# Will this change to a Trainium2 kernel pass its check?

The kernel runs 3 model parts in a row (loftr, wavlm, wan) on the 8 cores of one Trainium2 chip. It is written with Tile and Bass and kept as a source tree under src/, which a build step joins into one file. The check builds it, runs it in the instruction-level simulator with the race detector on, and compares the outputs with a reference. The source before the change passes.

## The change

~~~diff
--- a/src/common/banks.py
+++ b/src/common/banks.py
@@ -21,7 +21,7 @@
     FOLD, ROWS = 2, 3
 class Wan:
     MEM_TURNED = (0, 1, 2)
-    MOD, SLOT_BIAS, TABLES = 7, 5, (4, 5)
+    MOD, SLOT_BIAS, TABLES = 6, 5, (4, 5)
     SUM, SQUARES = 6, 7
     PROJECTED = (0, 1, 2, 3)
     KEY_SQUARES, QUERY_SQUARES = 4, 5
--- a/src/wan/cross.py
+++ b/src/wan/cross.py
@@ -6,12 +6,13 @@
 from src.wan.crosskv import pieces
 from src.wan.output import halves, quarters, tiles
 ALU = mybir.AluOpType
-def cross(h, k, t):
+def cross(h, k, t, q, keys):
     have = []
     nc, pe, act, dve = h.nc, h.pe, h.act, h.dve
-    pe.wait(dve, dve.n)
-    pe.wait(act, act.n)
+    pe.wait(dve, q)
     def score(pair, out):
+        if pair % 2 == 0:
+            pe.wait(*keys[pair // 2])
         for hh in range(2):
             ins = nc.tensor.matmul(
                 out, lhsT=t["n_q2p"][:, pair, 2 * hh : 2 * hh + 2, :], rhs=t["n_k2T"][:, 2 * pair + hh, :],
--- a/src/wan/crosskv.py
+++ b/src/wan/crosskv.py
@@ -48,6 +48,7 @@
         ins = nc.vector.tensor_scalar(_rows(t, tt), _rows(t, tt), t["n_r2"][:, tt : tt + 1], None, ALU.mult)
     return dve.up(ins)
 def turn_keys(h, k, t, banks, normed):
+    have = []
     nc, pe, act, dve = h.nc, h.pe, h.act, h.dve
     vecs = k["vecs2"]
     pe.wait(dve, normed)
@@ -71,5 +72,6 @@
                 ins = nc.scalar.activation(out, src, ACT.Copy, scale=g)
             else:
                 ins = nc.vector.tensor_scalar(out, src, g, None, ALU.mult)
-        lane.up(ins)
+        have.append((lane, lane.up(ins)))
+    return have
 
--- a/src/wan/layer.py
+++ b/src/wan/layer.py
@@ -14,8 +14,8 @@
 def modulation(h, k, t, part):
     with h.section(f"wan_mod{part}"):
         mod.columns(h, k, t, h.bank[Wan.MOD], part)
-        h.pe.holds(*_names(t, f"wmod{part}", "sc"), h.bank[7])
-        h.dve.holds(t[f"n_msend{part}"], k["vecs2"], h.bank[7])
+        h.pe.holds(*_names(t, f"wmod{part}", "sc"), h.bank[Wan.MOD])
+        h.dve.holds(t[f"n_msend{part}"], k["vecs2"], h.bank[Wan.MOD])
 def keep_warm(h, k, count, bank=7):
     with h.section("warm"):
         warm(h, k, h.bank[bank], count)
@@ -85,9 +85,9 @@
     with h.section("wan_tokens"):
         x2b = output.output(h, k, t, w["w_y"][:, :, :])
         normed = crosskv.normal_keys(h, k, t)
-        queries.queries(h, k, t, x2b)
-        crosskv.turn_keys(h, k, t, [h.bank[b] for b in Wan.KEYS_TURNED], normed)
-        cmix = cross.cross(h, k, t)
+        q = queries.queries(h, k, t, x2b)
+        keys = crosskv.turn_keys(h, k, t, [h.bank[b] for b in Wan.KEYS_TURNED], normed)
+        cmix = cross.cross(h, k, t, q, keys)
         x3b = cross.cross_output(h, k, t, cmix)
         norm.second_norm(h, k, t, x3b)
         h.table(GELU)
~~~

## Review

The diff moves Wan.MOD from bank 7 to bank 6 and narrows the waits at the start of cross. This read asks which bank numbers src/common/banks.py gives to each stage, and which of them share bank 6 or bank 7.

~~~text
$ cat -n src/common/banks.py | sed -n '1,60p'
1	class Loftr:
2	    TOKENS = 0
3	    SUM, SQUARES = 1, 2
4	    KEYS, VALUES, QUERIES = 3, (4, 5), 6
5	    KEYS_TURNED, VECTORS = 7, 7
6	    STATES = (0, 1, 2, 3)
7	    BEFORE = (0, 1)
8	    INSIDE, LATE_VECTORS = (4, 5), 6
9	    MIX, MIX_TURNED = (2, 3), 4
10	    OUTPUT = 5
11	    SOURCES = (3, 4)
12	    UP, DOWN = (6, 7), 0
13	    ROWS = 1
14	    SPARE = 3
15	    SPARE_LATE = 1
16	class Wavlm:
17	    KEYS, VALUES, QUERIES = 2, (3, 4), 5
18	    SCORES, TURNED, MIX = (0, 1, 2), (3, 4), (0, 1)
19	    VECTORS, SPARE = 7, 7
20	    OUTPUT, SUM, SQUARES, SPARE_NORM = 2, 6, 7, 2
21	    FOLD, ROWS = 2, 3
22	class Wan:
23	    MEM_TURNED = (0, 1, 2)
24	    MOD, SLOT_BIAS, TABLES = 7, 5, (4, 5)
25	    SUM, SQUARES = 6, 7
26	    PROJECTED = (0, 1, 2, 3)
27	    KEY_SQUARES, QUERY_SQUARES = 4, 5
28	    VALUES = (6, 7)
29	    KEY_SCALE, QUERY_SCALE = 6, 7
30	    SCORES, PROBS_TURNED = (0, 1, 2, 3, 4, 5), (6, 7)
31	    MIX_A, MIX_B, SPARE = 0, 1, 0
32	    OUTPUT, SPARE_OUTPUT = (2, 3), 5
33	    QUERIES, QUERY_SUM = (5, 6), 7
34	    KEYS_TURNED = (3, 4, 2)
35	    CROSS_SCORES, CROSS_TURNED, CROSS_MIX, SPARE_CROSS = (0, 1, 2), (3, 4), (0, 1), 7
36	    SPARE_NORM = 5
37	    FOLD, ROWS = (0, 1), (2, 3)
~~~

banks.py line 24 gives MOD bank 7, and lines 25, 28, 29, 30 and 33 put SUM, VALUES, KEY_SCALE, PROBS_TURNED and QUERIES on bank 6. This read asks how src/wan/layer.py defines modulation and the other stages.

~~~text
$ cat -n src/wan/layer.py | sed -n '1,80p'
1	from src.common.banks import Wan
2	from src.common import ffn
3	from src.common.lanes import GELU
4	from src.common.warm import warm
5	from src.wan import close, cross, crosskv, mod, norm, output, qkv, queries, rope, selfatt
6	from src.wan.config import B_UP, KA, KB, QA, QB, UP_ROWS, UP_TILES
7	def _names(t, *ns):
8	    return [t["n_" + n] for n in ns]
9	def cond(h, k, t):
10	    with h.section("wan_cond"):
11	        mod.silu(h, k, t)
12	        h.act.holds(t["n_mods"], k["vecs"])
13	        h.dve.holds(*_names(t, "sc", "mods"), k["vecs"])
14	def modulation(h, k, t, part):
15	    with h.section(f"wan_mod{part}"):
16	        mod.columns(h, k, t, h.bank[Wan.MOD], part)
17	        h.pe.holds(*_names(t, f"wmod{part}", "sc"), h.bank[7])
18	        h.dve.holds(t[f"n_msend{part}"], k["vecs2"], h.bank[7])
19	def keep_warm(h, k, count, bank=7):
20	    with h.section("warm"):
21	        warm(h, k, h.bank[bank], count)
22	        h.pe.holds(k["ident"], h.bank[bank])
23	def mem_columns(h, k, t):
24	    with h.section("wan_mem"):
25	        crosskv.turn_mem(h, k, t, [h.bank[b] for b in Wan.MEM_TURNED])
26	        h.pe.holds(*_names(t, "mem", "memT"), k["ident"], *h.bank[0:3])
27	        h.act.holds(t["n_memT"], h.bank[1])
28	        h.dve.holds(t["n_memT"], h.bank[0], h.bank[2])
29	def spread(h, k, t):
30	    with h.section("wan_spread"):
31	        mod.slot_bias(h, k, t, h.bank[Wan.SLOT_BIAS], mod.spread(h, t, 0))
32	        h.pe.holds(*_names(t, "raw", "mod0"), h.bank[5])
33	        h.dve.holds(*_names(t, "mod0", "modg0", "mods", "bslot", "btmp"), k["vecs2"], k["percore"], h.bank[5])
34	def spread_rest(h, t):
35	    with h.section("wan_spread_rest"):
36	        mod.spread(h, t, 1)
37	        h.dve.holds(*_names(t, "modg1", "mods"))
38	def fold(h, t, rows):
39	    with h.section("wan_fold"):
40	        mod.fold(h, t, rows)
41	        h.act.holds(*_names(t, "raw", "mods", "junk32"))
42	        h.dve.holds(*_names(t, "raw", "mods", "wf", "junk32"))
43	def rope_tables(h, k, t):
44	    with h.section("wan_tables"):
45	        rope.tables(h, k, t, [h.bank[b] for b in Wan.TABLES])
46	        h.pe.holds(t["n_dup"], k["ident"], *h.bank[4:6])
47	        h.act.holds(t["n_cs"], h.bank[5])
48	        h.dve.holds(*_names(t, "csn", "dup", "cs"), h.bank[4])
49	def input_norm(h, k, t, w):
50	    with h.section("wan_input"):
51	        norm.input_norm(h, k, t, w, lambda i: None)
52	        h.pe.holds(w["w_y"], w["w_sq"], k["ones"], *h.bank[6:8])
53	        h.act.holds(w["w_c"], w["w_sq"], w["w_rs"], h.bank[7])
54	        h.dve.holds(w["w_y"], w["w_c"], w["w_rs"], t["n_wn"], *h.bank[6:8])
55	def queries_keys(h, k, t):
56	    with h.section("wan_qk"):
57	        qkv.project(h, k, t)
58	        h.pe.holds(*_names(t, "ng", "wf", "sqr"), k["cols"], *h.bank[0:6])
59	        h.act.holds(*_names(t, "sqr", "bslot"), *h.bank[0:6])
60	        h.dve.holds(*_names(t, "kq", "bslot"), k["vecs2"], *h.bank[0:6])
61	def values_rope(h, k, t):
62	    with h.section("wan_rope"):
63	        done = []
64	        for i, slot in enumerate((KA, KB, QA, QB)):
65	            done.append(rope.rotate(
66	                h, k, t, at=qkv.AT[slot], n=qkv.WIDTH[slot], bank=h.bank[Wan.PROJECTED[i]], buffer=i % 2, free=done[i - 2] if i > 1 else 0,
67	                table=512 if slot == QB else 0))
68	        qkv.values(h, t)
69	        h.pe.holds(*_names(t, "ng", "wf", "kq"), k["swap"], *h.bank[0:4], *h.bank[6:8])
70	        h.act.holds(t["n_v"], *h.bank[6:8])
71	        h.dve.holds(*_names(t, "v", "kq", "cs", "t1", "t2", "rot"), *h.bank[0:4], *h.bank[6:8])
72	def self_attention(h, k, t):
73	    with h.section("wan_selfatt"):
74	        keys, rq = selfatt.scales(h, k, t)
75	        selfatt.attention(h, k, t, keys, rq)
76	        h.pe.holds(*_names(t, "sg", "rot", "p", "v", "pT"), k["ones"], k["ident"], *h.bank)
77	        h.act.holds(*_names(t, "rk", "rq", "p", "neg", "tot", "pT", "send", "bslot"), *h.bank)
78	        h.dve.holds(*_names(t, "rk", "rq", "rot", "p", "neg", "tot", "pT", "send", "bslot"), k["percore"], *h.bank)
79	def zeros(h, t):
80	    with h.section("wan_zeros"):
~~~

The bank table shows the sharing but not the waits. This read asks how src/wan/cross.py uses the two opening waits, which banks it writes, and which tiles its matrix products read.

~~~text
$ cat -n src/wan/cross.py | sed -n '1,80p'
1	from concourse import mybir
2	from src.common import attend, matmul
3	from src.common.banks import Wan
4	from src.common.warm import filler
5	from src.wan.config import N
6	from src.wan.crosskv import pieces
7	from src.wan.output import halves, quarters, tiles
8	ALU = mybir.AluOpType
9	def cross(h, k, t):
10	    have = []
11	    nc, pe, act, dve = h.nc, h.pe, h.act, h.dve
12	    pe.wait(dve, dve.n)
13	    pe.wait(act, act.n)
14	    def score(pair, out):
15	        for hh in range(2):
16	            ins = nc.tensor.matmul(
17	                out, lhsT=t["n_q2p"][:, pair, 2 * hh : 2 * hh + 2, :], rhs=t["n_k2T"][:, 2 * pair + hh, :],
18	                start=hh == 0, stop=hh == 1, skip_group_check=True,
19	            )
20	        return ins
21	    done = attend.weights(
22	        h, k, score=score, banks=[h.bank[b] for b in Wan.CROSS_SCORES], p=t["n_p2"], pT=t["n_pT2"], neg=t["n_neg"], total=t["n_tot"], turn_banks=[h.bank[b] for b in Wan.CROSS_TURNED],
23	        fill=filler(h, k, h.bank[Wan.SPARE_CROSS]),
24	    )
25	    for part in range(2):
26	        bank = h.bank[Wan.CROSS_MIX[part]]
27	        pe.wait(*done[part])
28	        for i in range(6):
29	            head = part * 6 + i
30	            for rt in range(2):
31	                q = t["n_pT2"][:, (head // 2) * 2 + rt, (head % 2) * N : (head % 2) * N + N]
32	                for core, c, width, row in pieces(head):
33	                    ins = nc.tensor.matmul(
34	                        bank[row : row + width, i * N : i * N + N], lhsT=t["n_kv2g"][:, core, rt, 1, c : c + width], rhs=q,
35	                        start=rt == 0, stop=rt == 1, skip_group_check=True,
36	                    )
37	        mixed = pe.up(ins)
38	        lane, copy = (act, nc.scalar.copy) if part else (dve, nc.vector.tensor_copy)
39	        lane.wait(pe, mixed)
40	        have.append((lane, lane.up(copy(t["n_cmix"][:, part * 6 : part * 6 + 6, :], tiles(bank)))))
41	    return have
42	def cross_output(h, k, t, cmix):
43	    nc, pe, act, dve = h.nc, h.pe, h.act, h.dve
44	    done = matmul.square(
45	        h, banks=[h.bank[b] for b in Wan.OUTPUT], w=quarters(t, "co"), x=t["n_cmix"], bias=t["n_bias"][:, 2, :], pick=k["pick64"],
46	        ready=halves(lambda c: pe.wait(*c), cmix))
47	    x3b = []
48	    for b in range(2):
49	        cols = slice(6 * b, 6 * b + 6)
50	        dve.wait(pe, done[b])
51	        x3 = dve.up(nc.vector.tensor_tensor(t["n_x3"][:, cols, :], tiles(h.bank[Wan.OUTPUT[b]]), t["n_x2"][:, cols, :], ALU.add))
52	        act.wait(dve, x3)
53	        x3b.append(act.up(nc.scalar.copy(t["n_x3b"][:, cols, :], t["n_x3"][:, cols, :])))
54	    return x3b
~~~

The diff makes turn_keys return one lane and count for each group. This read asks how src/wan/crosskv.py loops over groups, on which engine each group is evacuated, and which slices of the key tile each writes.

~~~text
$ cat -n src/wan/crosskv.py | sed -n '1,80p'
1	from concourse import mybir
2	from src.common import norms
3	from src.wan.config import D, EPS, G_CK, G_CQ
4	ALU, ACT = mybir.AluOpType, mybir.ActivationFunctionType
5	BF16 = mybir.dt.bfloat16
6	def turn_mem(h, k, t, banks):
7	    nc, pe, act, dve = h.nc, h.pe, h.act, h.dve
8	    for b, bank in enumerate(banks):
9	        view = bank[:, :].bitcast(BF16)
10	        for i in range(4):
11	            for tt in range(2):
12	                at = i * 256 + tt * 128
13	                src = t["n_mem"][:, tt, (b * 4 + i) * 128 : (b * 4 + i) * 128 + 128]
14	                ins = nc.tensor.transpose(view[:, at : at + 128], src, k["ident"][:, :])
15	        turned = pe.up(ins)
16	        lane, copy = (act, nc.scalar.copy) if b % 2 else (dve, nc.vector.tensor_copy)
17	        lane.wait(pe, turned)
18	        have = lane.up(copy(t["n_memT"][:, b * 4 : b * 4 + 4, :], view.rearrange("p (k r) -> p k r", r=256)))
19	        pe.wait(lane, have)
20	def project(h, k, t, banks):
21	    nc, pe = h.nc, h.pe
22	    counts = []
23	    for tt, bank in enumerate(banks):
24	        out = bank[:, 0:384]
25	        nc.tensor.matmul(out, lhsT=k["ones"][0:1, :], rhs=t["n_bckv"][0:1, :], start=True, stop=False)
26	        for kk in range(12):
27	            ins = nc.tensor.matmul(out, lhsT=t["n_memT"][:, kk, tt * 128 : tt * 128 + 128], rhs=t["n_wckv"][:, kk, :], start=False, stop=kk == 11)
28	        counts.append(pe.up(ins))
29	    return counts
30	def store(h, t, banks, counts):
31	    nc, act, dve = h.nc, h.act, h.dve
32	    for tt, bank in enumerate(banks):
33	        lane, copy = (act, nc.scalar.copy) if tt else (dve, nc.vector.tensor_copy)
34	        lane.wait(h.pe, counts[tt])
35	        lane.holds(t["n_kvs2"], at=lane.up(copy(t["n_kvs2"][:, tt, :, :], bank[:, 0:384].rearrange("p (a c) -> p a c", a=2))))
36	def pieces(head):
37	    core, at = divmod(head * 128, 192)
38	    return [(core, at, 128, 0)] if at <= 64 else [(core, at, 64, 0), (core + 1, 0, 64, 64)]
39	def _rows(t, tt):
40	    return t["n_kv2g"][:, :, tt, 0, :]
41	def normal_keys(h, k, t):
42	    nc, act, dve = h.nc, h.act, h.dve
43	    for tt in range(2):
44	        junk = t["n_junk"][:, :].rearrange("p (r c) -> p r c", r=8)
45	        act.then(nc.scalar.activation(junk, _rows(t, tt), ACT.Square, accum_out=t["n_r2"][:, tt : tt + 1]))
46	    dve.wait(act, norms.rsqrt(h, t["n_r2"][:, :], t["n_r2"][:, :], 1.0 / D, EPS))
47	    for tt in range(2):
48	        ins = nc.vector.tensor_scalar(_rows(t, tt), _rows(t, tt), t["n_r2"][:, tt : tt + 1], None, ALU.mult)
49	    return dve.up(ins)
50	def turn_keys(h, k, t, banks, normed):
51	    nc, pe, act, dve = h.nc, h.pe, h.act, h.dve
52	    vecs = k["vecs2"]
53	    pe.wait(dve, normed)
54	    act.wait(dve, dve.up(nc.vector.tensor_tensor(t["n_gg"][:, :], vecs[:, G_CQ : G_CQ + 12], vecs[:, G_CK : G_CK + 12], ALU.mult)))
55	    dve.wait(dve, dve.n)
56	    for b, bank in enumerate(banks):
57	        view = bank[:, :].bitcast(BF16)
58	        for i in range(4):
59	            head = b * 4 + i
60	            for tt in range(2):
61	                for core, c, width, row in pieces(head):
62	                    out = view[row : row + width, i * 256 + tt * 128 : i * 256 + tt * 128 + 128]
63	                    ins = nc.tensor.transpose(out, _rows(t, tt)[:, core, c : c + width], k["ident"][:, :])
64	        turned = pe.up(ins)
65	        lane = act if b % 2 else dve
66	        lane.wait(pe, turned)
67	        for i in range(4):
68	            head = b * 4 + i
69	            out, src, g = t["n_k2T"][:, head, :], view[:, i * 256 : i * 256 + 256], t["n_gg"][:, head : head + 1]
70	            if lane is act:
71	                ins = nc.scalar.activation(out, src, ACT.Copy, scale=g)
72	            else:
73	                ins = nc.vector.tensor_scalar(out, src, g, None, ALU.mult)
74	        lane.up(ins)
~~~

turn_keys fills banks 3, 4 and 2 for groups 0, 1 and 2, drained by DVE, ACT and DVE, while cross scores use banks 0, 1 and 2. Hazard A is bank 2 overwritten by a score before DVE drains group 2; B is the turned banks 3 and 4; C is queries outputs under wait q; D is MOD on bank 6. For hazard C the return value of queries.queries matters, since the new wait makes PE wait until DVE's count reaches it. This read asks what src/wan/queries.py returns and which engine writes the last slice of n_q2p.

~~~text
$ cat -n src/wan/queries.py | sed -n '1,70p'
1	import math
2	from concourse import mybir
3	from src.common import matmul, norms
4	from src.common.banks import Wan
5	from src.wan.config import D, EPS, KT, N, SCALE
6	from src.wan.output import halves, quarters, tiles
7	ALU, ACT = mybir.AluOpType, mybir.ActivationFunctionType
8	def queries(h, k, t, x2b):
9	    nc, pe, act, dve = h.nc, h.pe, h.act, h.dve
10	    banks = [h.bank[b] for b in Wan.QUERIES]
11	    done = matmul.square(
12	        h, banks=banks, w=quarters(t, "cq"), x=t["n_x2b"], bias=t["n_bias"][:, 1, :], pick=k["pick64"],
13	        ready=halves(lambda c: pe.wait(act, c), x2b))
14	    pe.holds(*(t[f"n_wcq{q}"] for q in range(4)), at=done[1])
15	    total = h.bank[Wan.QUERY_SUM][:, 0:N]
16	    for b, bank in enumerate(banks):
17	        act.wait(pe, done[b])
18	        sq = act.up(nc.scalar.activation(t["n_sq"][:, 6 * b : 6 * b + 6, :], tiles(bank), ACT.Square))
19	        pe.wait(act, sq)
20	        for i in range(6):
21	            kk = 6 * b + i
22	            ins = nc.tensor.matmul(total, lhsT=k["ones"][:, :], rhs=t["n_sq"][:, kk, :], start=kk == 0, stop=kk == KT - 1)
23	    act.wait(pe, pe.up(ins))
24	    scale = norms.rsqrt(h, t["n_rs"][:, :], total, 1.0 / D, EPS, factor=math.log(SCALE))
25	    dve.wait(act, scale)
26	    rs = t["n_rs"][:, :].unsqueeze(1).unsqueeze(1).to_broadcast([128, 3, 2, N])
27	    for b, bank in enumerate(banks):
28	        out = t["n_q2p"][:, 3 * b : 3 * b + 3, 0:4:3, :]
29	        ins = nc.vector.tensor_tensor(out, bank[:, 0:384].rearrange("p (a e n) -> p a e n", e=2, n=N), rs, ALU.mult)
30	    return dve.up(ins)
~~~

For hazards A and B the order of scores, reads and turns is set in the shared attention code. This read asks in src/common/attend.py which bank each pair is scored into and what the PE waits for before each score.

~~~text
$ cat -n src/common/attend.py | sed -n '1,80p'
1	from concourse import mybir
2	from src.common import softmax
3	BF16 = mybir.dt.bfloat16
4	def weights(h, k, *, score, banks, p, pT, neg, total, turn_banks, fill):
5	    nc, pe, act, dve = h.nc, h.pe, h.act, h.dve
6	    scored = []
7	    for b, bank in enumerate(banks):
8	        for i in range(2):
9	            ins = score(2 * b + i, bank[:, i * 256 : (i + 1) * 256])
10	        scored.append(pe.up(ins))
11	    fill(3)
12	    done = {}
13	    exps = {}
14	    def maxima(b):
15	        dve.wait(pe, scored[b])
16	        top = softmax.row_max(h, banks[b][:, :].rearrange("p (a r) -> p a r", a=2), neg[:, 2 * b : 2 * b + 2])
17	        act.wait(dve, top)
18	        for pair in (2 * b, 2 * b + 1):
19	            src = banks[b][:, (pair % 2) * 256 : (pair % 2) * 256 + 256]
20	            exps[pair] = softmax.row_exp(h, src, p[:, pair, :], neg[:, pair : pair + 1], total[:, pair : pair + 1])
21	    def normal(b):
22	        dve.wait(act, exps[2 * b + 1])
23	        return softmax.divide(h, p, total, slice(2 * b, 2 * b + 2))
24	    maxima(0)
25	    maxima(1)
26	    ready = [normal(0)]
27	    maxima(2)
28	    ready += [normal(1), normal(2)]
29	    for part, bank in enumerate(turn_banks):
30	        view = bank[:, 0:384].bitcast(BF16)
31	        for i in range(3):
32	            pair = part * 3 + i
33	            if pair in (2, 4):
34	                fill(1)
35	            pe.wait(dve, ready[pair // 2])
36	            for rt in range(2):
37	                at = (i * 2 + rt) * 128
38	                ins = nc.tensor.transpose(view[:, at : at + 128], p[:, pair, rt * 128 : (rt + 1) * 128], k["ident"][:, :])
39	        turned = pe.up(ins)
40	        lane, copy = (act, nc.scalar.copy) if part else (dve, nc.vector.tensor_copy)
41	        lane.wait(pe, turned)
42	        done[part] = (lane, lane.up(copy(pT[:, part * 6 : part * 6 + 6, :], view.rearrange("p (a t) -> p a t", t=128))))
43	    return done
~~~

attend.py lines 7 to 9 put pairs 2b and 2b+1 into bank b; with keys[pair // 2], PE waits on keys[2] before it writes bank 2 (pairs 4 and 5); that is the count of the bank's own drain, raised at crosskv.py line 74. Hazard D remains: which lines of src call modulation, keep_warm, input_norm and other stages around it, and in what order?

~~~text
$ grep -rnE 'modulation\(|keep_warm\(|input_norm\(|token_stages\(|values_rope\(|self_attention\(|spread_rest\(|spread\(|wan\.cond\(|rope_tables\(|queries_keys\(' src
src/wan/norm.py:5:def input_norm(h, k, t, w, ready):
src/wan/layer.py:14:def modulation(h, k, t, part):
src/wan/layer.py:19:def keep_warm(h, k, count, bank=7):
src/wan/layer.py:29:def spread(h, k, t):
src/wan/layer.py:31:        mod.slot_bias(h, k, t, h.bank[Wan.SLOT_BIAS], mod.spread(h, t, 0))
src/wan/layer.py:34:def spread_rest(h, t):
src/wan/layer.py:36:        mod.spread(h, t, 1)
src/wan/layer.py:43:def rope_tables(h, k, t):
src/wan/layer.py:49:def input_norm(h, k, t, w):
src/wan/layer.py:51:        norm.input_norm(h, k, t, w, lambda i: None)
src/wan/layer.py:55:def queries_keys(h, k, t):
src/wan/layer.py:61:def values_rope(h, k, t):
src/wan/layer.py:72:def self_attention(h, k, t):
src/wan/layer.py:84:def token_stages(h, k, t, w):
src/wan/mod.py:26:def spread(h, t, part):
src/schedule.py:48:    wan.cond(h, k, n)
src/schedule.py:61:    wan.keep_warm(h, k, 16)
src/schedule.py:70:    wan.modulation(h, k, n, 0)
src/schedule.py:74:    wan.spread(h, k, n)
src/schedule.py:76:    wan.keep_warm(h, k, 10)
src/schedule.py:81:    wan.rope_tables(h, k, n)
src/schedule.py:83:    wan.keep_warm(h, k, 8)
src/schedule.py:87:    wan.input_norm(h, k, n, w)
src/schedule.py:89:    wan.modulation(h, k, n, 1)
src/schedule.py:91:    wan.keep_warm(h, k, 10)
src/schedule.py:95:    wan.queries_keys(h, k, n)
src/schedule.py:97:    wan.values_rope(h, k, n)
src/schedule.py:98:    wan.keep_warm(h, k, 6, bank=5)
src/schedule.py:101:    wan.self_attention(h, k, n)
src/schedule.py:106:    wan.keep_warm(h, k, 14)
src/schedule.py:107:    wan.spread_rest(h, n)
src/schedule.py:112:    wan.token_stages(h, k, n, w)
src/schedule.py:126:    wan.keep_warm(h, k, 12)
~~~

Hazard D also needs the readers and writers of the modulation bank. This read asks how mod.columns in src/wan/mod.py writes and drains its bank, and what it waits for first.

~~~text
$ cat -n src/wan/mod.py | sed -n '1,80p'
1	from concourse import bass, mybir
2	from src.common.consts import HALF
3	from src.wan.config import B_MOD, B_SLOT, COND, GATE1, SCALE1, SCALE2, SHIFT1
4	ALU, ACT = mybir.AluOpType, mybir.ActivationFunctionType
5	def silu(h, k, t):
6	    nc, act, dve = h.nc, h.act, h.dve
7	    cond = k["vecs"][:, COND : COND + 12]
8	    e = t["n_mods"][:, 0:12]
9	    act.wait(dve, dve.up(nc.vector.tensor_scalar(e, cond, -1.0, 80.0, ALU.mult, ALU.min)))
10	    dve.wait(act, act.up(nc.scalar.activation(e, e, ACT.Exp)))
11	    dve.then(nc.vector.tensor_scalar(e, e, 1.0, None, ALU.add))
12	    dve.then(nc.vector.reciprocal(e, e))
13	    return dve.up(nc.vector.tensor_tensor(t["n_sc"][:, :], e, cond, ALU.mult))
14	def columns(h, k, t, bank, part):
15	    nc, pe, dve = h.nc, h.pe, h.dve
16	    first, count = (0, 3) if part == 0 else (3, 6)
17	    for n in range(count):
18	        for kk in range(12):
19	            ins = nc.tensor.matmul(
20	                bank[:, n : n + 1], lhsT=t[f"n_wmod{part}"][:, kk, n * 128 : n * 128 + 128], rhs=t["n_sc"][:, kk : kk + 1],
21	                start=kk == 0, stop=kk == 11,
22	            )
23	    dve.wait(pe, pe.up(ins))
24	    b = k["vecs2"][:, B_MOD + first : B_MOD + first + count]
25	    dve.up(nc.vector.tensor_tensor(t[f"n_msend{part}"][:, :], bank[:, 0:count], b, ALU.add))
26	def spread(h, t, part):
27	    nc, dve = h.nc, h.dve
28	    g, m = t[f"n_modg{part}"], t["n_mods"]
29	    first = 0 if part == 0 else GATE1
30	    scale = SCALE1 if part == 0 else SCALE2
31	    if part == 0:
32	        nc.vector.tensor_copy(t["n_mod0"][:, :], g[:, SHIFT1 : SHIFT1 + 12])
33	    dve.then(nc.vector.tensor_copy(m[:, first : first + g.shape[1]], g[:, :]))
34	    return dve.up(nc.vector.tensor_scalar(m[:, scale : scale + 12], g[:, scale - first : scale - first + 12], 1.0, None, ALU.add))
35	def slot_bias(h, k, t, bank, ready):
36	    nc, pe, dve = h.nc, h.pe, h.dve
37	    pe.wait(dve, ready)
38	    for i in range(6):
39	        for kk in range(12):
40	            ins = nc.tensor.matmul(
41	                bank[:, i : i + 1], lhsT=t["n_raw"][:, kk, i // 2, (i % 2) * 128 : (i % 2) * 128 + 128],
42	                rhs=t["n_mod0"][:, kk : kk + 1], start=kk == 0, stop=kk == 11,
43	            )
44	    dve.wait(pe, pe.up(ins))
45	    pair = bank[:, 0:6].rearrange("p (a e) -> p a e", e=2)
46	    out = t["n_bslot"][:, 0:6].rearrange("p (a e) -> p a e", e=2)
47	    tmp = t["n_btmp"][:, 0:6].rearrange("p (a e) -> p a e", e=2)
48	    mask = [k["percore"][:, HALF + i : HALF + i + 1] for i in range(2)]
49	    for slot in range(2):
50	        ins = nc.vector.tensor_scalar(tmp[:, :, slot], pair[:, :, 0], mask[slot], None, ALU.mult)
51	    dve.then(ins)
52	    for slot in range(2):
53	        ins = nc.vector.scalar_tensor_tensor(out[:, :, slot], pair[:, :, 1], mask[1 - slot], tmp[:, :, slot], ALU.mult, ALU.add)
54	    dve.then(ins)
55	    return dve.up(nc.vector.tensor_tensor(t["n_bslot"][:, 0:6], t["n_bslot"][:, 0:6], k["vecs2"][:, B_SLOT : B_SLOT + 6], ALU.add))
56	def fold(h, t, rows):
57	    nc, act, dve = h.nc, h.act, h.dve
58	    wf = t["n_wf"][:, :, :, :].rearrange("p k (a e) c -> p k a e c", e=2)
59	    halves = [h.me(e) % 2 for e in (nc.scalar, nc.vector)]
60	    done = []
61	    for kk in rows:
62	        for slot in range(2):
63	            at = [x * 128 if slot == 0 else (1 - x) * 128 for x in halves]
64	            low = t["n_raw"][:, 6 + kk, :, bass.ds(at[0], 128)]
65	            top = t["n_raw"][:, kk, :, bass.ds(at[1], 128)]
66	            tmp = t["n_junk32"][:, slot, :, :]
67	            if len(done) > 1:
68	                act.wait(dve, done[-2])
69	            have = act.up(nc.scalar.activation(tmp, low, ACT.Copy, scale=t["n_mods"][:, SCALE1 + 6 + kk : SCALE1 + 7 + kk]))
70	            dve.wait(act, have)
71	            done.append(dve.up(nc.vector.scalar_tensor_tensor(
72	                wf[:, kk, :, slot, :], top, t["n_mods"][:, SCALE1 + kk : SCALE1 + kk + 1], tmp, ALU.mult, ALU.add)))
~~~

The counts returned by up and taken by wait, and the meaning of holds and section, decide every hazard here, and mod.columns showed no wait of its own by PE before lines 17 to 22 write the bank. This read asks in src/common/lanes.py how a section makes one stage wait for tiles held by an earlier one.

~~~text
$ cat -n src/common/lanes.py | sed -n '1,80p'
1	from contextlib import contextmanager
2	LN_EXP, GELU = "natural_log_exp_and_others", "gelu_apprx_tanh_and_others"
3	class Lane:
4	    def __init__(self, tc, engine, name):
5	        self.e, self.sem, self.n, self.held = engine, tc.alloc_semaphore(name), 0, []
6	    def up(self, ins, by=1):
7	        ins.then_inc(self.sem, by)
8	        self.n += by
9	        return self.n
10	    def then(self, ins):
11	        self.wait(self, self.up(ins))
12	        return self.n
13	    def wait(self, lane, count):
14	        if count:
15	            self.e.wait_ge(lane.sem, count)
16	    def holds(self, *tensors, at=None):
17	        self.held.append((at, [t[:] for t in tensors]))
18	class Hands:
19	    def __init__(self, tc):
20	        self.tc, self.nc = tc, tc.nc
21	        nc = tc.nc
22	        self.pe, self.act, self.dve, self.pool = (
23	            Lane(tc, e, n) for e, n in ((nc.tensor, "pe"), (nc.scalar, "act"), (nc.vector, "dve"), (nc.gpsimd, "pool"))
24	        )
25	        self.sp = Lane(tc, nc.sync, "sp")
26	        self.lanes = [self.pe, self.act, self.dve, self.pool, self.sp]
27	        self._me = {}
28	        self.bank = [nc.alloc_psum_tensor(f"bank{i}", [128, 512]) for i in range(8)]
29	    def me(self, engine):
30	        key = str(engine.engine)
31	        if key not in self._me:
32	            self._me[key] = engine.partition_id()
33	        return self._me[key]
34	    def table(self, name):
35	        self.nc.scalar.preload_act_table_set(name)
36	    @contextmanager
37	    def section(self, name, extra=()):
38	        done = {}
39	        lanes = [*self.lanes, *extra]
40	        for lane in lanes:
41	            lane.n, lane.held = 0, []
42	        with self.tc.tile_critical(name=name, done=done):
43	            yield
44	            for lane in lanes:
45	                assert lane.n or not lane.held, f"{name}: {lane.sem} holds tensors but never counts"
46	                if lane.n:
47	                    done[(lane.sem, lane.n)] = []
48	                for at, tensors in lane.held:
49	                    done.setdefault((lane.sem, at or lane.n), []).extend(tensors)
~~~

schedule.py line 87 runs input_norm on bank 6 two lines before modulation part 1, and lanes.py lines 37 to 49 hand each section to tile_critical with done counts per tensor, restarting counts at zero. How tile_critical orders sections is still unread. This asks which pages of docs explain done and the entry of tile_critical.

~~~text
$ grep -rnE 'done=|tile_critical.*(clear|reset|semaphore|enter|exit|wait)' docs
(library or docs, not printed)
~~~

The docs grep pointed to 02-tile.md lines 118 to 160: where do engines of a section with done wait?

~~~text
$ cat -n docs/trainium-docs/programming-models/02-tile.md | sed -n '116,166p'
(library or docs, not printed)
~~~

02-tile.md line 153 says of a section with done that Tile holds a body instruction back until prior uses of the tensors it touches are over, and that later code that depends on what the body does with a tile named in done waits for that tile's value. No named hazard stayed open on the lines read.

## Verdict

1. The change moves the modulation columns from bank 7 to bank 6 and replaces two full waits in cross.py lines 12 and 13 by DVE count q and one count per key group.
2. Bank 6: PE writes it and DVE drains it (mod.py 17 to 25), and both changed holds name it. In a section with done, Tile holds a body instruction back until prior uses of the tensors it touches are over (02-tile.md 153), such as input_norm's DVE use, held at wan/layer.py 54. Later code whose order hangs on this use of the bank waits for the values in the new holds.
3. Operands: heads 4g to 4g+3 form group g (crosskv.py 59), and pairs 2g and 2g+1 read those heads (cross.py 17), so keys[pair // 2] covers n_k2T. Count q follows the n_q2p writes of queries.py 27 to 30.
4. The heaviest risk is bank 2, which DVE drains for group 2 and scores overwrite. attend.py 7 to 9 puts pairs 4 and 5 there, behind keys[2], which is that drain's count. Closed.
5. Turned banks 3 and 4 were drained under keys[0] and keys[1], both waited before the transposes.
6. Filler bank 7 and query banks 5 and 6: ACT's reads precede scale, DVE waits on scale, and q follows. Closed.
7. The loop's local q in cross.py 31 rebinds the parameter only after its wait. No hazard fires.

Forecast: passes.

## The check

~~~text
tile_stack_loftr_wavlm_wan.py: 46 modules, 2140 lines
Relative error of output 0 in the simulator: 3.018e-03
Relative error of output 1 in the simulator: 8.437e-03
Relative error of output 2 in the simulator: 8.076e-03
1 passed
~~~

## What the pass rests on

The run passed with relative errors of 3.018e-03, 8.437e-03 and 8.076e-03, so the simulator agrees. The wait on keys[2] before pair 4 now looks like the one carrying most. This asks where the library raises a race.

~~~text
$ grep -rnE 'RaceCondition|potentially conflicting|detect_race' lib/concourse
(library or docs, not printed)
~~~

The pass did not show which tile lay under heads 8 to 11 of n_k2T, at WM 12288 plus 8 times 512 bytes, that is WM 16384. This asks which tiles of src are placed in WM.

~~~text
$ grep -rnE '"WM"' src
src/wan/plan.py:14:    ("n_wckv", [128, 12, 384], BF16, "WM", 18432),
src/wan/plan.py:20:    ("n_kvs2", [128, 2, 2, 192], BF16, "WM", 12288),
src/wan/plan.py:21:    ("n_kv2g", [128, 8, 2, 2, 192], BF16, "WM", 0),
src/wan/plan.py:22:    ("n_k2T", [128, 12, 256], BF16, "WM", 12288),
src/wan/plan.py:40:    ("n_cs", [128, 2, 768], BF16, "WM", 24576),
src/wan/plan.py:49:    ("n_pT", [128, 4, 768], BF16, "WM", 18432),
src/wan/plan.py:71:    ("n_hid", [112, 5, 512], BF16, "WM", 18432),
src/wan/plan.py:76:    ("n_yall0", [64, 8, 768], BF16, "WM", 0),
src/loftr/plan.py:22:    ("l_qa", [128, 12, 128], BF16, "WM", 0),
src/loftr/plan.py:23:    ("l_qb", [128, 12, 128], BF16, "WM", 3072),
src/loftr/plan.py:30:    ("l_sm", [80, 12, 128], BF16, "WM", 6144),
~~~

The library grep pointed to race_detector.pyi lines 41 to 53, where PsumBankConflict is a kind of RaceCondition, and plan.py line 20 shows n_kvs2 on the first bytes of n_k2T. This read asks what sort of overlap PsumBankConflict names.

~~~text
$ cat -n lib/concourse/race_detector.pyi | sed -n '36,75p'
(library or docs, not printed)
~~~

race_detector.pyi lines 44 to 49 count it as a conflict, reads included, when two engines touch one PSUM bank in the same quadrant of 32 partitions and no order stands between them. Safety rests on keys[2] before pair 4, since attend.py lines 7 to 9 put pairs 4 and 5 in bank 2. This patch keeps the waits of pairs 0 and 2 alone; does the check then stop on bank 2 or n_k2T?

The wait of pair 4 on keys[2] orders PE behind DVE's last drain in turn_keys (counted at crosskv.py line 74 before the change). It guards bank 2, which DVE still reads while pairs 4 and 5 would overwrite it, and heads 8 to 11 of n_k2T, which DVE still writes while those scores read them. The waits on q, keys[0] and keys[1] do not reach that count. Without it, PE passes on to pair 4 with no wait that reaches this last drain, so the race detector should likely stop the simulated run.

~~~diff
--- a/src/wan/cross.py
+++ b/src/wan/cross.py
@@ -11,7 +11,7 @@
     nc, pe, act, dve = h.nc, h.pe, h.act, h.dve
     pe.wait(dve, q)
     def score(pair, out):
-        if pair % 2 == 0:
+        if pair in (0, 2):
             pe.wait(*keys[pair // 2])
         for hh in range(2):
             ins = nc.tensor.matmul(
~~~

The build should succeed and the run should end in a data race between PE and DVE, likely reported on n_k2T or bank 2 at the score matmul of cross.py. An uninitialized read of n_k2T is the less likely message.

~~~text
tile_stack_loftr_wavlm_wan.py: 46 modules, 2140 lines
E   concourse.bass_interp.WorkerRaceCondition: Worker process crashed during simulation: 1 (exit code 1), 2 (exit code 1), 3 (exit code 1), 4 (exit code 1), 5 (exit code 1), 6 (exit code 1), 7 (exit code 1), 8 (exit code 1)
E   Worker 1 raised bass_rust.RaceCondition: Single-core race (core 0)
E   READ(timed_kernel/n_k2T_220) without proper synchronization with prior op WRITE(timed_kernel/n_k2T_220) which is DVE instruction #173, but this READ is only synchronized with DVE instructions through #172.
E   Prior Instruction I-4432 : DVE TensorScalarPtr wait:S[pe]>=130 out=[dt.bfloat16@timed_kernel/n_k2T_220_set+2048:[[3072, 128], [1, 256]]] in=[dt.bfloat16@bank2_set:[[1024, 128], [1, 256]], dt.float32@timed_kernel/n_gg_230_set+8:[[12, 128], [1, 1]]] op0=AluOpType.mult reverse0=False op1=AluOpType.bypass reverse1=False apply_transpose=False is_tensor_scalar_addr=False is_scalar_tensor_tensor=False is_tensor_tensor_scan=False negate_second_output=False  layer=timed_kernel
E   Current Instruction I-4447 :  PE Matmult out=[dt.float32@bank2_set:[[512, 128], [1, 256]]] in=[dt.bfloat16@timed_kernel/n_k2T_220_set+2048:[[3072, 128], [1, 256]], dt.bfloat16@timed_kernel/n_q2p_260_set+1024:[[1536, 128], [1, 128]]] start_tensor_calc=True stop_tensor_calc=False tile_size=(128, 128) tile_position=(0, 0)  layer=timed_kernel
E   Prior WRITE AP: PhysicalAccessPattern(ap=[[3072, 128], [1, 256]], offset=2048, dtype=dt.bfloat16, dynamic_ap_info=None, memref='timed_kernel/n_k2T_220', memsetref='timed_kernel/n_k2T_220_set', shape_register=None, bass_ap=None)
E   Current READ AP: PhysicalAccessPattern(ap=[[3072, 128], [1, 256]], offset=2048, dtype=dt.bfloat16, dynamic_ap_info=None, memref='timed_kernel/n_k2T_220', memsetref='timed_kernel/n_k2T_220_set', shape_register=None, bass_ap=None)
E   Shadow view of prior WRITE:2037
E   Shadow view of current READ:2037
E   Prior Instruction Traceback:
E     File "test_sim_stack_loftr_wavlm_wan.py", line 1161, in test_tile_stack_loftr_wavlm_wan
E       _rtest()
E     File "test_sim_stack_loftr_wavlm_wan.py", line 867, in test_tile_stack_loftr_wavlm_wan
E       _ret = tile_stack_loftr_wavlm_wan_kernel(tc, ins, outs)
E     File "src/main.py:17, in tile_stack_loftr_wavlm_wan_kernel
E       schedule__run(tc, ins, outs)
E     File "src/schedule.py:112, in schedule__run
E       wan_layer__token_stages(h, k, n, w)
E     File "src/wan/layer.py:89, in wan_layer__token_stages
E       keys = wan_crosskv__turn_keys(h, k, t, [h.bank[b] for b in common_banks__Wan.KEYS_TURNED], normed)
E     File "src/wan/crosskv.py:74, in wan_crosskv__turn_keys
E       ins = nc.vector.tensor_scalar(out, src, g, None, wan_crosskv__ALU.mult)
E   Current Instruction Traceback:
E     File "test_sim_stack_loftr_wavlm_wan.py", line 1161, in test_tile_stack_loftr_wavlm_wan
E       _rtest()
E     File "test_sim_stack_loftr_wavlm_wan.py", line 867, in test_tile_stack_loftr_wavlm_wan
E       _ret = tile_stack_loftr_wavlm_wan_kernel(tc, ins, outs)
E     File "src/main.py:17, in tile_stack_loftr_wavlm_wan_kernel
E       schedule__run(tc, ins, outs)
E     File "src/schedule.py:112, in schedule__run
E       wan_layer__token_stages(h, k, n, w)
E     File "src/wan/layer.py:90, in wan_layer__token_stages
E       cmix = wan_cross__cross(h, k, t, q, keys)
E     File "src/wan/cross.py:22, in wan_cross__cross
E       done = common_attend__weights(
E     File "src/common/attend.py:9, in common_attend__weights
E       ins = score(2 * b + i, bank[:, i * 256 : (i + 1) * 256])
E     File "src/wan/cross.py:17, in score
E       ins = nc.tensor.matmul(
E   caused by RuntimeError: in instruction I-4447: OpDebugInfo(OpDebugInfoData { op_name: None, tensorizer_id: None, filename: Some("tile_stack_loftr_wavlm_wan.py"), lineno: Some(1114), bass_funcname: Some("wan_cross__cross.<locals>.score"), kernel_name: Some("test_tile_stack_loftr_wavlm_wan:timed_kernel"), 
E   (The other workers' errors are in this exception's `raised`, and on stderr.)
1 failed
~~~

## Why

In the changed src/wan/cross.py, PE waits on keys[2] before it scores pair 4. That count comes from DVE's last drain in turn_keys (src/wan/crosskv.py), which reads bank 2 and writes heads 8 to 11 of n_k2T. The changed kernel passed; with this wait alone removed, worker 1 raised RaceCondition: PE's read of n_k2T at offset 2048, head 8, was ordered only through DVE instruction #172, while the write was #173. The same matmul wrote bank 2, but the reported conflict is on n_k2T, so the bank hazard is not isolated; nor are the waits on q, keys[0] and keys[1], or the move of Wan.MOD to bank 6.

In these runs the kernel held where PE waited for DVE's last n_k2T drain before scoring pair 4, and failed where its waits on DVE stopped short of that drain.

Read before the verdict: src/common/banks.py:1-60, src/wan/layer.py:1-80, src/wan/cross.py:1-80, src/wan/crosskv.py:1-80, src/wan/queries.py:1-70, src/common/attend.py:1-80, src/wan/mod.py:1-80, src/common/lanes.py:1-80, docs/trainium-docs/programming-models/02-tile.md:116-166.
